# Will this change to a Trainium2 kernel pass its check?

The kernel runs 3 model parts in a row (siglip, confl, internlm) on the 8 cores of one Trainium2 chip. It is written with Tile and Bass and kept as a source tree under src/, which a build step joins into one file. The check builds it, runs it in the instruction-level simulator with the race detector on, and compares the outputs with a reference. The source before the change passes.

## The change

~~~diff
--- a/src/common/outputs.py
+++ b/src/common/outputs.py
@@ -4,10 +4,9 @@
         out = full[256 * h : 256 * h + 256, w * g : w * g + w].rearrange("(u r i) w -> r u i w", u=2, r=8)
         part = src[32 * g : 32 * g + 32, :].rearrange_multi_partition("(u i) w -> u i w", u=2)
         nc.gpsimd.remote_dma_broadcast_einops(out, part, remote_sem=sem, local_sem=s.sent, repeat="R u i w -> S R u i w")
-def send_blocks(nc, s, full, src, sem):
-    out = full.rearrange("(r i) (q w) -> r i q w", r=8, q=8)
+def send_blocks(nc, s, every, src, sem):
     part = src.rearrange_multi_partition("(q i) w -> q i w", q=8)
-    nc.gpsimd.remote_dma_broadcast_einops(out, part, remote_sem=sem, local_sem=s.sent, repeat="R q i w -> S R i q w")
+    nc.gpsimd.remote_dma_broadcast_einops(every, part, remote_sem=sem, local_sem=s.sent, repeat="R q i w -> S (R i) q w")
 def store(eng, out, full):
     view = lambda t: t.rearrange("(p r) c -> p (r c)", p=128)
     eng.dma_start(out=view(out), in_=view(full))
--- a/src/common/plan.py
+++ b/src/common/plan.py
@@ -23,6 +23,7 @@
                 ("recv0", [128, 2, 1152], BF), ("recv1", [128, 2, 1152], BF), ("hid0", [128, 5, 256], BF), ("hid1", [128, 5, 256], BF))
     yield chain(22528, 50176, ("h1", [128, 9, 512], BF), ("xnat", [128, 4, 1152], BF), ("xn1_0", [128, 1152], BF), ("xn1_1", [128, 1152], BF),
                 ("st1", [128, 4, 3, 6], F), ("mv1", [128, 4, 2], F), ("nx1", [128, 2, 2], F), ("nw1", [128, 2, 2, 2], F), ("x64", [64, 1152], BF))
+    yield chain(50176, 55296, ("y2all", [128, 8, 256], BF))
     yield chain(55296, 67776, ("qT", [128, 2, 512], BF), ("kT", [128, 2, 512], BF), ("V", [128, 4, 144], BF), ("P", [128, 3, 512], BF),
                 ("PT", [128, 2, 512], BF), ("mixT", [128, 2, 512], BF), ("sm", [128, 4, 4], F))
     yield chain(67776, 86272, ("cs", [128, 2, 4, 32], BF), ("cexp", [128, 8, 128], BF), ("cosT", [128, 512], BF), ("sinT", [128, 512], BF), ("swap", [128, 128], BF),
@@ -42,6 +43,6 @@
     yield chain(128480, 144864, ("iw_qkv", [128, 16, 512], BF))
     yield chain(175584, SLAB, ("kTc", [128, 128, 128], BF), ("ics", [128, 2, 64], BF))
     yield chain(55296, 67776, ("rowS", [1, 5632], BF))
-    yield chain(191968, 208352, ("rowT", [1, 1920], BF))
+    yield chain(191968, 208352, ("rowT", [1, 1920], BF), ("sg_qkv", [128, 3, 9, 144], BF))
     yield chain(86272, 94464, ("normS", [128, 2, 288], BF), ("normL", [128, 8, 256], BF))
 
--- a/src/schedule.py
+++ b/src/schedule.py
@@ -16,8 +16,8 @@
 ACT = mybir.ActivationFunctionType
 BF = mybir.dt.bfloat16
 TAIL = "junk hI it1 it2 rot vN snew qb qI sT im isum iP iPb idiag iPT hall1 ident ident32 ics iw_qkv kTc xown recv0 sel selg brow st mv tot nw tmp0 normO gsum y1_0 y1_1"
-LAST = "vN idiag iPT v0 v1 v2 v3 mixI iw_o part0 recv0 perm y1_1 sel y2"
-LATER = "y2 mixI y1_0 hI it1 it2 rot vN snew qb qI sT im isum iP iPb idiag iPT".split()
+LAST = "vN idiag iPT v0 v1 v2 v3 mixI iw_o part0 recv0 perm y1_1 sel y2 y2all"
+LATER = "y2 y2all mixI y1_0 hI it1 it2 rot vN snew qb qI sT im isum iP iPb idiag iPT".split()
 def prologue(nc, a, s, stream, ins, vs, vc, vt):
     splan.vectors(vs, ins)
     vectors.load(nc.scalar, vs, a["rowS"], s.vec_in)
@@ -163,7 +163,7 @@
         a.place(table)
     s, stream = Sems(tc), Stream(tc)
     vs, vc, vt = vectors.Vectors(), vectors.Columns(), vectors.Vectors()
-    full = [nc.dram_tensor(f"full{i}", list(o.shape), BF) for i, o in enumerate(outs)]
+    full = [nc.dram_tensor(f"full{i}", list(o.shape), BF) for i, o in enumerate(outs[0:2])]
     with tc.tile_critical(name="blocks", done={(s.fin, 1): a.listed(None, range(8), LATER) + [full[0][:, :]]}):
         prologue(nc, a, s, stream, ins, vs, vc, vt)
         later_loads(nc, a, s, stream, ins)
@@ -178,13 +178,13 @@
             nc.sync.wait_ge(sem, n)
         nc.sync.nop().then_inc(s.fin1, 1)
     outputs.store(nc.sync, outs[1], full[1])
-    with tc.tile_critical(name="last", done={(s.fin2, 1): a.listed(LAST, (0, 1, 2, 3, 5, 6)) + [full[2][:, :]]}):
+    with tc.tile_critical(name="last", done={(s.fin2, 1): a.listed(LAST, (0, 1, 2, 3, 5, 6))}):
         mix.values(nc, a, s, stream)
         mix.project(nc, a, s, stream)
         mix.collect(nc, a, s, 7)
-        outputs.send_blocks(nc, s, full[2], a["y2"][:, :], s.last)
+        outputs.send_blocks(nc, s, a["y2all"][:, :, :], a["y2"][:, :], s.last)
         nc.gpsimd.wait_ge(s.sent, 16 * (1 + 24 + 12 + 16 + 1 + 1))
         nc.gpsimd.wait_ge(s.last, 16)
         nc.gpsimd.nop().then_inc(s.fin2, 1)
-    outputs.store(nc.sync, outs[2], full[2])
+    nc.sync.dma_start(out=outs[2][:, :], in_=a["y2all"][:, :, :].rearrange("p q w -> p (q w)"))
 
--- a/src/siglip/layer.py
+++ b/src/siglip/layer.py
@@ -4,23 +4,23 @@
 from src.siglip.config import D, DH, EPS, FF, K, W
 ACT = mybir.ActivationFunctionType
 def start(nc, a, s, stream, rows, finish):
-    qkv.fold(nc, a, s, stream)
     for pair in range(2):
         for j in range(2):
             entry.statistics(nc, a, 2 * pair + j, stream.at(plan.X0 + 2 * pair + j))
         entry.normalize(nc, a, s, pair)
         if pair == 0:
-            qkv.scale(nc, a, s, 0)
+            qkv.scale(nc, a, s, stream, 0)
         for j in range(2):
             entry.turn(nc, a, s, 2 * pair + j)
             entry.keep(nc, a, s, 2 * pair + j)
         if pair == 0:
-            qkv.scale_k(nc, a, s)
+            qkv.scale_k(nc, a, s, stream)
             finish()
-            qkv.biases(nc, a, s, rows)
         else:
-            qkv.scale(nc, a, s, 2)
+            qkv.scale(nc, a, s, stream, 2)
         qkv.keys(nc, a, s, pair)
+    qkv.fold(nc, a, s, stream)
+    qkv.biases(nc, a, s, rows)
     qkv.keep(nc, a, s)
     qkv.values(nc, a, s)
     entry.residual(nc, a, s)
--- a/src/siglip/qkv.py
+++ b/src/siglip/qkv.py
@@ -5,7 +5,7 @@
 ACT = mybir.ActivationFunctionType
 BANKS = (4, 7, 5, 6)
 def fold(nc, a, s, stream):
-    t, w, ps, bias = nc.tensor, a["sw_qkv"], a.f32(4, 6), a["biasA"]
+    t, w, ps, bias = nc.tensor, a["sw_qkv"], a.f32(0, 6), a["biasA"]
     t.wait_ge(s.col_act, 1)
     for i in range(3):
         t.wait_ge(*stream.at(plan.WQ + i))
@@ -13,27 +13,25 @@
             out = ps[0:DH, 2 * i + hd : 2 * i + hd + 1]
             for c in range(K):
                 x = t.matmul(out, w[:, i, c, hd * DH : hd * DH + DH], bias[:, c : c + 1], start=c == 0, stop=c == K - 1, skip_group_check=True)
-        x.then_inc(s.fold_pe, 1)
-def scale(nc, a, s, i):
-    w = a["sw_qkv"][:, i, :, :]
+    x.then_inc(s.fold_pe, 1)
+def scale(nc, a, s, stream, i):
     nc.vector.wait_ge(s.col_act, 1)
-    nc.vector.wait_ge(s.fold_pe, i + 1)
-    nc.vector.tensor_tensor(w, w, a["gainA"][:, :].unsqueeze(2).broadcast_to([128, K, QKV]), ALU.mult).then_inc(s.fold_w, 1)
-def scale_k(nc, a, s):
-    nc.scalar.wait_ge(s.fold_pe, 2)
+    nc.vector.wait_ge(*stream.at(plan.WQ + i))
+    gain = a["gainA"][:, :].unsqueeze(2).broadcast_to([128, K, QKV])
+    nc.vector.tensor_tensor(a["sg_qkv"][:, i, :, :], a["sw_qkv"][:, i, :, :], gain, ALU.mult).then_inc(s.fold_w, 1)
+def scale_k(nc, a, s, stream):
+    nc.scalar.wait_ge(s.col_act, 1)
+    nc.scalar.wait_ge(*stream.at(plan.WK))
     for c in range(K):
-        w = a["sw_qkv"][:, 1, c, :]
-        x = nc.scalar.activation(w, w, ACT.Copy, scale=a["gainA"][:, c : c + 1])
+        x = nc.scalar.activation(a["sg_qkv"][:, 1, c, :], a["sw_qkv"][:, 1, c, :], ACT.Copy, scale=a["gainA"][:, c : c + 1])
     x.then_inc(s.fold_k, 1)
 def biases(nc, a, s, rows):
-    nc.vector.wait_ge(s.fold_pe, 3)
-    nc.vector.tensor_tensor(a["qkvb"][0:DH, :], a.f32(4, 6)[0:DH, :], rows[0:DH, 0:6], ALU.add).then_inc(s.fold_dve, 1)
+    nc.vector.wait_ge(s.fold_pe, 1)
+    nc.vector.tensor_tensor(a["qkvb"][0:DH, :], a.f32(0, 6)[0:DH, :], rows[0:DH, 0:6], ALU.add).then_inc(s.fold_dve, 1)
 def keys(nc, a, s, h):
-    t, h1, w = nc.tensor, a["h1"], a["sw_qkv"]
+    t, h1, w = nc.tensor, a["h1"], a["sg_qkv"]
     t.wait_ge(s.n1_act, 2 * h + 2)
     t.wait_ge(s.n1_evd, 2 * h + 2)
-    if not h:
-        t.wait_ge(s.fold_dve, 1)
     for g in range(4):
         i, hd = g // 2, g % 2
         t.wait_ge(*((s.fold_w, 1), (s.fold_k, 1))[i])
@@ -46,14 +44,16 @@
         i, hd = g // 2, g % 2
         ps, b = a.f32(BANKS[g])[0:DH, :], a["qkvb"][0:DH, g : g + 1]
         if i:
+            nc.scalar.wait_ge(s.fold_dve, 1)
             nc.scalar.wait_ge(s.qk_pe, 5 + g)
             nc.scalar.activation(a["kT"][0:DH, hd, :], ps, ACT.Identity, bias=b).then_inc(s.qk_act, 1)
         else:
             nc.vector.wait_ge(s.qk_pe, 5 + g)
             nc.vector.tensor_scalar(a["qT"][0:DH, hd, :], ps, b, SCALE, ALU.add, ALU.mult).then_inc(s.qk_dve, 1)
 def values(nc, a, s):
-    t, h1, w = nc.tensor, a["h1"], a["sw_qkv"]
+    t, h1, w = nc.tensor, a["h1"], a["sg_qkv"]
     t.wait_ge(s.fold_w, 2)
+    t.wait_ge(s.fold_dve, 1)
     for u in range(4):
         ps = a.f32(u, QKV)
         for c in range(K):
~~~

## Review

The change moves the scaled SigLIP weights into a new tile sg_qkv, moves the bias fold to PSUM bank 0, and replaces full[2] with y2all. This look at src/common/plan.py asks which tiles share the byte ranges given to sg_qkv and y2all.

~~~text
$ cat -n src/common/plan.py | sed -n '1,60p'
1	from concourse import mybir
2	BF, F = mybir.dt.bfloat16, mybir.dt.float32
3	SLAB = 208896
4	def chain(o, end, *items):
5	    out = {}
6	    for name, shape, dtype in items:
7	        n = 4 if dtype == F else 2
8	        for s in shape[1:]:
9	            n *= s
10	        out[name] = (o, shape, dtype)
11	        o += -(-n // 32) * 32
12	    assert o <= end, (items[0][0], o, end)
13	    return out
14	def tables():
15	    yield chain(0, 2176, ("ident", [128, 128], BF), ("sel", [128, 2, 32], BF), ("gsum", [128, 128], F), ("selg", [4, 128], BF), ("perm", [128, 128], BF),
16	                ("fold", [128, 32], F), ("ident32", [128, 128], F), ("junk", [128, 8], F))
17	    yield chain(2176, 11072, ("biasA", [128, 9], BF), ("gainA", [128, 9], F), ("colC", [128, 96], BF), ("vecS", [128, 64], F), ("vecC", [128, 96], F), ("taps", [128, 15], F),
18	                ("brow", [4, 8, 288], BF), ("qkvb", [128, 6], F))
19	    yield chain(11072, 22528, ("xown", [128, 2, 288], F), ("xn0", [128, 288], BF), ("xn1", [128, 288], BF), ("tmp0", [128, 288], F), ("tmp1", [128, 288], F),
20	                ("normO", [128, 2, 256], BF), ("hsend0", [128, 288], BF), ("hsend1", [128, 288], BF), ("st", [128, 2, 6], F),
21	                ("mv", [128, 2, 2], F), ("tot", [128, 2, 4], F), ("nw", [128, 2, 2, 4], F), ("y0_0", [128, 288], BF), ("y0_1", [128, 288], BF), ("y1_0", [128, 256], BF), ("y1_1", [128, 256], BF), ("y2", [128, 256], BF))
22	    yield chain(22528, 55296, ("hall0", [128, 8, 288], BF), ("hall1", [128, 8, 288], BF), ("part0", [128, 2, 1152], BF), ("part1", [128, 2, 1152], BF),
23	                ("recv0", [128, 2, 1152], BF), ("recv1", [128, 2, 1152], BF), ("hid0", [128, 5, 256], BF), ("hid1", [128, 5, 256], BF))
24	    yield chain(22528, 50176, ("h1", [128, 9, 512], BF), ("xnat", [128, 4, 1152], BF), ("xn1_0", [128, 1152], BF), ("xn1_1", [128, 1152], BF),
25	                ("st1", [128, 4, 3, 6], F), ("mv1", [128, 4, 2], F), ("nx1", [128, 2, 2], F), ("nw1", [128, 2, 2, 2], F), ("x64", [64, 1152], BF))
26	    yield chain(55296, 67776, ("qT", [128, 2, 512], BF), ("kT", [128, 2, 512], BF), ("V", [128, 4, 144], BF), ("P", [128, 3, 512], BF),
27	                ("PT", [128, 2, 512], BF), ("mixT", [128, 2, 512], BF), ("sm", [128, 4, 4], F))
28	    yield chain(67776, 86272, ("cs", [128, 2, 4, 32], BF), ("cexp", [128, 8, 128], BF), ("cosT", [128, 512], BF), ("sinT", [128, 512], BF), ("swap", [128, 128], BF),
29	                ("diag", [128, 15, 128], BF), ("uT", [128, 526], BF), ("qraw", [128, 512], BF), ("kraw", [128, 512], BF), ("vraw", [128, 2, 256], BF), ("rt", [128, 2, 256], F),
30	                ("sig", [128, 2, 256], F), ("cst", [128, 4, 6], F), ("cmv", [128, 4, 2], F), ("csq", [128, 2, 4], F), ("ctot", [128, 2, 4], F), ("cstall", [128, 8, 8], F), ("cn", [128, 4, 128], BF))
31	    yield chain(67776, 86272, ("hI", [128, 8, 128], BF), ("it1", [128, 384], F), ("it2", [128, 384], F), ("rot", [128, 384], F), ("vN", [128, 128], BF),
32	                ("snew", [128, 2], F), ("qb", [128, 256], BF), ("qI", [128, 128, 2], BF), ("sT", [128, 256], F), ("im", [128, 4], F), ("isum", [128, 8], F),
33	                ("iP", [128, 2, 128], F), ("iPb", [128, 2, 128], BF), ("idiag", [128, 2, 128], BF), ("iPT", [128, 128, 2], BF), ("mixI", [128, 256], BF))
34	    yield chain(77536, 86272, ("rowL", [4, 10, 256], BF))
35	    yield chain(94880, 128480, ("sw_qkv", [128, 3, 9, 144], BF), ("sw_o", [72, 2, 1152], BF), ("sw_up", [128, 9, 538], BF), ("sw_down", [128, 5, 1152], BF))
36	    yield chain(94464, 102656, ("v0", [128, 32, 128], BF))
37	    yield chain(144864, 153056, ("v1", [128, 32, 128], BF))
38	    yield chain(102656, 110848, ("iw_o", [128, 2, 2048], BF))
39	    yield chain(112096, 128480, ("v2", [128, 32, 128], BF), ("v3", [128, 32, 128], BF))
40	    yield chain(128480, 175584, ("cw_f1up", [128, 8, 512], BF), ("cw_f1down", [128, 4, 1024], BF), ("cw_qkv", [128, 3, 8, 128], BF), ("cw_o", [128, 1, 1024], BF),
41	                ("cw_pw1", [128, 2, 8, 128], BF), ("cw_pw2", [128, 1, 1024], BF), ("cw_f2up", [128, 8, 512], BF), ("cw_f2down", [128, 4, 1024], BF))
42	    yield chain(128480, 144864, ("iw_qkv", [128, 16, 512], BF))
43	    yield chain(175584, SLAB, ("kTc", [128, 128, 128], BF), ("ics", [128, 2, 64], BF))
44	    yield chain(55296, 67776, ("rowS", [1, 5632], BF))
45	    yield chain(191968, 208352, ("rowT", [1, 1920], BF))
46	    yield chain(86272, 94464, ("normS", [128, 2, 288], BF), ("normL", [128, 8, 256], BF))
~~~

With 3840 bytes of rowT first, sg_qkv (7776 bytes) takes 195808 to 203584, inside kTc (175584 to 208352). y2all takes 50176 to 54272, over hid0 (50176 to 52736) and part of hid1 (52736 to 55296). This look at src/schedule.py asks when kTc is loaded and behind which waits.

~~~text
$ cat -n src/schedule.py | sed -n '14,90p'
14	from src.siglip import layer as siglip
15	from src.siglip import plan as splan
16	ACT = mybir.ActivationFunctionType
17	BF = mybir.dt.bfloat16
18	TAIL = "junk hI it1 it2 rot vN snew qb qI sT im isum iP iPb idiag iPT hall1 ident ident32 ics iw_qkv kTc xown recv0 sel selg brow st mv tot nw tmp0 normO gsum y1_0 y1_1"
19	LAST = "vN idiag iPT v0 v1 v2 v3 mixI iw_o part0 recv0 perm y1_1 sel y2"
20	LATER = "y2 mixI y1_0 hI it1 it2 rot vN snew qb qI sT im isum iP iPb idiag iPT".split()
21	def prologue(nc, a, s, stream, ins, vs, vc, vt):
22	    splan.vectors(vs, ins)
23	    vectors.load(nc.scalar, vs, a["rowS"], s.vec_in)
24	    splan.load(nc, a, stream, ins)
25	    consts.make(nc, a, s)
26	    splan.load_rest(nc, a, stream, ins)
27	    pid = nc.sync.partition_id()
28	    cplan.load(nc, a, stream, ins, pid)
29	    cplan.vectors(vc, vt, ins, pid)
30	    iplan.vectors(vc, ins)
31	    vectors.load(nc.sync, vt, a["rowT"], s.vec_in3)
32	    vectors.load_columns(nc.sync, vc, a["colC"], s.vec_in2)
33	    iplan.keys(nc, a, stream, ins, 0)
34	    nc.tensor.wait_ge(s.con_dve, 1)
35	    ps, loaded = a.f32(7, vs.w), (s.vec_in, 16 * len(vs.loads))
36	    vectors.columns(nc, a, vs, a["rowS"], ps, loaded, s.vec_pe, slice(0, 18))
37	    nc.scalar.wait_ge(s.vec_pe, 1)
38	    nc.scalar.copy(a["biasA"][:, :], ps[:, 0:9])
39	    nc.scalar.copy(a["gainA"][:, :], ps[:, 9:18]).then_inc(s.col_act, 1)
40	    entry.residual_load(nc, a, s, ins, nc.gpsimd.partition_id())
41	    nc.tensor.wait_ge(s.col_act, 1)
42	    vectors.columns(nc, a, vs, a["rowS"], ps, loaded, s.vec_pe, slice(18, None))
43	def later_loads(nc, a, s, stream, ins):
44	    nc.sync.wait_ge(s.gat[1], 48)
45	    nc.sync.wait_ge(s.vec_pe, 3)
46	    iplan.keys(nc, a, stream, ins, 1)
47	    iplan.weights(nc, a, stream, ins)
48	    iplan.last(nc, a, stream, ins)
49	    nc.sync.wait_ge(s.dn_pe, 40)
50	    nc.sync.wait_ge(s.gat[1], 64)
51	    iplan.values(nc, a, stream, ins)
52	def blocks(nc, a, s, stream, vs, vc, vt, full):
53	    S, C = (lambda n: a["vecS"][:, vs.col[n] :]), (lambda n: a["vecC"][:, vc.col[n] :])
54	    C1 = lambda n: C(n)[:, 0:1]
55	    key = lambda c: keys.chunk(nc, a, s, stream, c, (4, 7))
56	    got = lambda h, k, row, factor: chain.collect(nc, a, s, h, k, cplan.ROW[row][1], factor, stream.at(cplan.ROW[row][0]))
57	    take = lambda h: chain.handover(nc, a, s, h, 1, 288, stream.at(splan.BD))
58	    go = lambda h, k, n: chain.settle(nc, a, s, h, k, n)
59	    out = lambda h, k: own.launch(nc, a, s, h, k, 256)
60	    def finish():
61	        vectors.keep(nc, a.f32(7, vs.w), a["vecS"][:, 0 : vs.w], (s.vec_pe, 2), s.vec_dve)
62	        for eng in (nc.scalar, nc.vector, nc.tensor):
63	            eng.wait_ge(s.vec_dve, 1)
64	    siglip.start(nc, a, s, stream, S("b_q"), finish)
65	    siglip.mixes(nc, a, s, stream)
66	    table(nc, a, ACT.Gelu_apprx_tanh, 0)
67	    sgo = lambda h: siglip.settle(nc, a, s, h)
68	    up_bias = a["vecS"][:, vs.col["b_up"] : vs.col["b_up"] + 4], S("b_up_t")
69	    siglip.up(nc, a, s, stream, 0, up_bias, {1: lambda: siglip.collect(nc, a, s, stream, 1), 2: lambda: sgo(1), 4: lambda: own.launch(nc, a, s, 1, 0, 288)})
70	    nc.tensor.wait_ge(s.at_x, 4)
71	    vectors.columns(nc, a, vt, a["rowT"], a.f32(4, 15), (s.vec_in3, 16), s.vec_pe)
72	    vectors.keep(nc, a.f32(4, 15), a["taps"][:, :], (s.vec_pe, 3), s.vec_dve)
73	    vectors.keep(nc, a["colC"][:, 0 : vc.w], a["vecC"][:, 0 : vc.w], (s.vec_in2, 16 * len(vc.loads)), s.vec_dve)
74	    for eng in (nc.scalar, nc.vector):
75	        eng.wait_ge(s.vec_dve, 3)
76	    tables.expand(nc, a, s, stream, a["taps"])
77	    siglip.down(nc, a, s, stream, 0, {})
78	    nc.tensor.wait_ge(s.vec_dve, 3)
79	    tables.norms(nc, a, s, stream)
80	    nc.vector.wait_ge(s.tab_act, 7)
81	    siglip.up(nc, a, s, stream, 1, up_bias, {2: lambda: take(0), 4: lambda: go(0, 1, 0)})
82	    siglip.down(nc, a, s, stream, 1, {1: lambda: out(0, 1)})
83	    table(nc, a, ACT.Silu, 1)
84	    nc.tensor.wait_ge(s.tab_act, 7)
85	    tables.turn(nc, a, s)
86	    up1 = lambda h, hooks: ff.up(nc, a, s, stream, h, "f1", 10 + 4 * h, 2, C("b_f1up"), cplan.F1UP, hooks)
87	    down1 = lambda h, hooks: ff.down(nc, a, s, stream, h, "f1", 10 + 4 * h, (24 + 4 * h, 18 + 4 * h, 6), cplan.F1DOWN, hooks)
88	    up1(0, {0: lambda: take(1), 1: lambda: go(1, 1, 0)})
89	    down1(0, {0: lambda: out(1, 1)})
90	    nc.tensor.wait_ge(s.tab_dve, 3)
~~~

The prologue calls iplan.keys with index 0 at line 33; index 1 follows waits on s.gat[1] 48 and s.vec_pe 3 at lines 44 to 46. Hazards: kTc halves loading over sg_qkv, remote y2all over hid0 and hid1, bank 0 sharing, and lost waits in keys. This grep asks where kTc, hid tiles, gat, last and the fold semaphores appear.

~~~text
$ grep -rnE 'kTc|"hid|hid\{|\.gat\b|s\.last\b|fold_|qkv\.|sw_qkv|def keys' src
src/schedule.py:18:TAIL = "junk hI it1 it2 rot vN snew qb qI sT im isum iP iPb idiag iPT hall1 ident ident32 ics iw_qkv kTc xown recv0 sel selg brow st mv tot nw tmp0 normO gsum y1_0 y1_1"
src/schedule.py:44:    nc.sync.wait_ge(s.gat[1], 48)
src/schedule.py:50:    nc.sync.wait_ge(s.gat[1], 64)
src/schedule.py:94:    cqkv.project(nc, a, s, stream, 0, 3, (26, 6), C1, lambda: got(1, 2, "b_f1down", 0.5))
src/schedule.py:97:    cqkv.rotate(nc, a, s, 0)
src/schedule.py:98:    cqkv.project(nc, a, s, stream, 1, 3, (26, 6), C1)
src/schedule.py:100:    cqkv.rotate(nc, a, s, 1)
src/schedule.py:116:    iqkv.fold(nc, a, s, stream, C("ilm_g0"), 0)
src/schedule.py:118:    iqkv.fold(nc, a, s, stream, C("ilm_g1"), 1)
src/schedule.py:145:    nc.gpsimd.wait_ge(s.gat[1], 96)
src/schedule.py:149:    iqkv.project(nc, a, s, 6, got)
src/schedule.py:152:    iqkv.rotate(nc, a, s, stream)
src/schedule.py:171:        for sem, n in ((s.gat[1], 96), (s.y_dve, 3), (s.yout0, 16 * 8), (s.il_dve, 1), (s.dn_act, 42), (s.dn_dve, 14), (s.up_act, 26), *(stream.at(iplan.ISIN + c) for c in range(5))):
src/schedule.py:185:        outputs.send_blocks(nc, s, full[2], a["y2"][:, :], s.last)
src/schedule.py:187:        nc.gpsimd.wait_ge(s.last, 16)
src/internlm/spread.py:29:    exchange.gather(nc, s, a["hall1"][:, :, 0:256], a["hsend1"][:, 0:256], s.gat[1])
src/internlm/plan.py:9:def keys(nc, a, stream, ins, part):
src/internlm/plan.py:12:        stream.load(nc.sync, KEYS + c, a["kTc"][:, KB * c : KB * c + KB, :], src[:, KB * c : KB * c + KB, :])
src/internlm/scores.py:12:        x = t.matmul(out[:, b, :], a["kTc"][:, b, :], a["qI"][:, b, :], start=b == 0, stop=b == B - 1, skip_group_check=True)
src/internlm/qkv.py:18:    v.wait_ge(s.gat[1], ARRIVE * arrived)
src/internlm/qkv.py:19:    nc.scalar.wait_ge(s.gat[1], ARRIVE * arrived)
src/internlm/keys.py:11:            x = t.transpose(ps[:, b * 128 : b * 128 + 128], a["kTc"][:, GROUP * n + b, :], a["ident"][:, :])
src/internlm/keys.py:14:        nc.scalar.copy(a["kTc"][:, GROUP * n : GROUP * n + GROUP, :].rearrange("p b s -> p (b s)"), ps).then_inc(s.kt_act, 1)
src/common/mlp.py:6:    t, hall, hid = nc.tensor, a[f"hall{h}"], a[f"hid{h}"]
src/common/mlp.py:7:    t.wait_ge(s.gat[h], ARRIVE * arrived)
src/common/plan.py:23:                ("recv0", [128, 2, 1152], BF), ("recv1", [128, 2, 1152], BF), ("hid0", [128, 5, 256], BF), ("hid1", [128, 5, 256], BF))
src/common/plan.py:35:    yield chain(94880, 128480, ("sw_qkv", [128, 3, 9, 144], BF), ("sw_o", [72, 2, 1152], BF), ("sw_up", [128, 9, 538], BF), ("sw_down", [128, 5, 1152], BF))
src/common/plan.py:43:    yield chain(175584, SLAB, ("kTc", [128, 128, 128], BF), ("ics", [128, 2, 64], BF))
src/common/own.py:51:    exchange.gather(nc, s, a[f"hall{h}"][:, :, 0:W], a[f"hsend{h}"][:, 0:W], s.gat[h])
src/common/own.py:52:    nc.gpsimd.wait_ge(s.gat[h], ARRIVE * (k + 1))
src/common/sems.py:6:sent kt_pe kt_act il_pe il_dve il_act il_sq fold_dve il_fold fold_pe fold_w fold_k hand_pe y_dve""".split()
src/common/sems.py:17:        self.gat, self.sct = (self.gat0, self.gat1), ((self.sct00, self.sct01), (self.sct10, self.sct11))
src/confl/ff.py:9:    lhs = lambda m, u: a[f"hid{h}"][:, m, u * 128 : u * 128 + 128]
src/confl/conv.py:14:    t.wait_ge(s.gat[h], ARRIVE * arrived)
src/confl/qkv.py:12:    t.wait_ge(s.gat[h], ARRIVE * arrived)
src/siglip/layer.py:7:    qkv.fold(nc, a, s, stream)
src/siglip/layer.py:13:            qkv.scale(nc, a, s, 0)
src/siglip/layer.py:18:            qkv.scale_k(nc, a, s)
src/siglip/layer.py:20:            qkv.biases(nc, a, s, rows)
src/siglip/layer.py:22:            qkv.scale(nc, a, s, 2)
(61 lines in all)
~~~

The grep pointed to src/internlm/plan.py lines 9 to 12 for the loads of kTc and to src/internlm/keys.py for its transposes; it cut 21 of 61 lines. This look asks which kTc blocks the call with index 0 loads and which the call with index 1 loads.

~~~text
$ cat -n src/internlm/plan.py | sed -n '1,45p'
1	KEYS = 42
2	W = KEYS + 8
3	WO, ICOS, ISIN = range(W + 6, W + 9)
4	VALS = W + 9
5	KB, VB = 16, 32
6	def vectors(vec, ins):
7	    for t in range(2):
8	        vec.add(f"ilm_g{t}", ins["internlm_g_a"][1024 * t : 1024 * t + 1024], 8)
9	def keys(nc, a, stream, ins, part):
10	    src = ins["internlm_k_past"].rearrange("b k s e -> s (b k) e")
11	    for c in range(4 * part, 4 * part + 4):
12	        stream.load(nc.sync, KEYS + c, a["kTc"][:, KB * c : KB * c + KB, :], src[:, KB * c : KB * c + KB, :])
13	def values(nc, a, stream, ins):
14	    src = ins["internlm_v_past"].rearrange("b k s e -> s (b k) e")
15	    for c in range(4):
16	        stream.load(nc.sync, VALS + c, a[f"v{c}"][:, :, :], src[:, VB * c : VB * c + VB, :])
17	def weights(nc, a, stream, ins):
18	    lo, i = 0, W
19	    for n in ("w_q", "w_k", "w_v"):
20	        w = ins[f"internlm_{n}"]
21	        for t in range(2):
22	            out = a["iw_qkv"][:, 8 * t : 8 * t + 8, lo : lo + w.shape[1]]
23	            stream.load(nc.sync, i, out, w[1024 * t : 1024 * t + 1024, :].rearrange("(p c) n -> p c n", c=8))
24	            i += 1
25	        lo += w.shape[1]
26	def last(nc, a, stream, ins):
27	    stream.load(nc.sync, WO, a["iw_o"][:, :, :], ins["internlm_w_o"].rearrange("(g p) n -> p g n", p=128))
28	    for i, n in ((ICOS, "cos"), (ISIN, "sin")):
29	        stream.load(nc.sync, i, a["ics"][:, i - ICOS, :], ins[f"internlm_{n}"].broadcast_to([128, 64]))
~~~

This look at src/siglip/qkv.py asks which PSUM banks and waits keys, keep and values use around the moved fold.

~~~text
$ cat -n src/siglip/qkv.py | sed -n '1,75p'
1	from concourse import mybir
2	from src.siglip import plan
3	from src.siglip.config import DH, HEADS, K, QKV, SCALE
4	ALU = mybir.AluOpType
5	ACT = mybir.ActivationFunctionType
6	BANKS = (4, 7, 5, 6)
7	def fold(nc, a, s, stream):
8	    t, w, ps, bias = nc.tensor, a["sw_qkv"], a.f32(4, 6), a["biasA"]
9	    t.wait_ge(s.col_act, 1)
10	    for i in range(3):
11	        t.wait_ge(*stream.at(plan.WQ + i))
12	        for hd in range(HEADS):
13	            out = ps[0:DH, 2 * i + hd : 2 * i + hd + 1]
14	            for c in range(K):
15	                x = t.matmul(out, w[:, i, c, hd * DH : hd * DH + DH], bias[:, c : c + 1], start=c == 0, stop=c == K - 1, skip_group_check=True)
16	        x.then_inc(s.fold_pe, 1)
17	def scale(nc, a, s, i):
18	    w = a["sw_qkv"][:, i, :, :]
19	    nc.vector.wait_ge(s.col_act, 1)
20	    nc.vector.wait_ge(s.fold_pe, i + 1)
21	    nc.vector.tensor_tensor(w, w, a["gainA"][:, :].unsqueeze(2).broadcast_to([128, K, QKV]), ALU.mult).then_inc(s.fold_w, 1)
22	def scale_k(nc, a, s):
23	    nc.scalar.wait_ge(s.fold_pe, 2)
24	    for c in range(K):
25	        w = a["sw_qkv"][:, 1, c, :]
26	        x = nc.scalar.activation(w, w, ACT.Copy, scale=a["gainA"][:, c : c + 1])
27	    x.then_inc(s.fold_k, 1)
28	def biases(nc, a, s, rows):
29	    nc.vector.wait_ge(s.fold_pe, 3)
30	    nc.vector.tensor_tensor(a["qkvb"][0:DH, :], a.f32(4, 6)[0:DH, :], rows[0:DH, 0:6], ALU.add).then_inc(s.fold_dve, 1)
31	def keys(nc, a, s, h):
32	    t, h1, w = nc.tensor, a["h1"], a["sw_qkv"]
33	    t.wait_ge(s.n1_act, 2 * h + 2)
34	    t.wait_ge(s.n1_evd, 2 * h + 2)
35	    if not h:
36	        t.wait_ge(s.fold_dve, 1)
37	    for g in range(4):
38	        i, hd = g // 2, g % 2
39	        t.wait_ge(*((s.fold_w, 1), (s.fold_k, 1))[i])
40	        ps = a.f32(BANKS[g])[0:DH, h * 256 : h * 256 + 256]
41	        for c in range(K):
42	            x = t.matmul(ps, w[:, i, c, hd * DH : hd * DH + DH], h1[:, c, h * 256 : h * 256 + 256], start=c == 0, stop=c == K - 1, skip_group_check=True)
43	        x.then_inc(s.qk_pe, 1)
44	def keep(nc, a, s):
45	    for g in range(4):
46	        i, hd = g // 2, g % 2
47	        ps, b = a.f32(BANKS[g])[0:DH, :], a["qkvb"][0:DH, g : g + 1]
48	        if i:
49	            nc.scalar.wait_ge(s.qk_pe, 5 + g)
50	            nc.scalar.activation(a["kT"][0:DH, hd, :], ps, ACT.Identity, bias=b).then_inc(s.qk_act, 1)
51	        else:
52	            nc.vector.wait_ge(s.qk_pe, 5 + g)
53	            nc.vector.tensor_scalar(a["qT"][0:DH, hd, :], ps, b, SCALE, ALU.add, ALU.mult).then_inc(s.qk_dve, 1)
54	def values(nc, a, s):
55	    t, h1, w = nc.tensor, a["h1"], a["sw_qkv"]
56	    t.wait_ge(s.fold_w, 2)
57	    for u in range(4):
58	        ps = a.f32(u, QKV)
59	        for c in range(K):
60	            x = t.matmul(ps, h1[:, c, u * 128 : u * 128 + 128], w[:, 2, c, :], start=c == 0, stop=c == K - 1)
61	        x.then_inc(s.v_pe, 1)
62	        eng, sem = ((nc.scalar, s.v_act), (nc.vector, s.v_dve))[u % 2]
63	        eng.wait_ge(s.v_pe, u + 1)
64	        (eng.tensor_copy if u % 2 else eng.copy)(a["V"][:, u, 0:QKV], ps).then_inc(sem, 1)
~~~

iplan.keys index 1 loads blocks 64 to 127, bytes 191968 to 208352, so only that load covers sg_qkv; index 0 ends at 191968. values and the moved fold share bank 0, and the vector branch of keep loses the cover that the fold_dve wait in keys gave its read of qkvb. This look asks how the later criticals declare their tiles.

~~~text
$ cat -n src/schedule.py | sed -n '124,192p'
124	        conv.project(nc, a, s, stream, h, (40 + 4 * j, 30 + 2 * j, 10 + 2 * j), {})
125	    nc.tensor.wait_ge(s.cv_dve, 4)
126	    key(5)
127	    got(1, 4, "b_pw2", 1.0)
128	    go(1, 4, 3)
129	    out(1, 4)
130	    for c in range(6, 8):
131	        key(c)
132	    up2 = lambda j, h, hooks: ff.up(nc, a, s, stream, h, "f2", 18 + 4 * j, 5, C("b_f2up"), cplan.F2UP, hooks)
133	    down2 = lambda j, h, hooks: ff.down(nc, a, s, stream, h, "f2", 18 + 4 * j, (48 + 4 * j, 34 + 4 * j, 14), cplan.F2DOWN, hooks)
134	    up2(0, 1, {0: lambda: got(0, 4, "b_pw2", 1.0), 1: lambda: go(0, 4, 3), 3: lambda: out(0, 4)})
135	    down2(0, 1, {})
136	    up2(1, 0, {3: lambda: got(1, 5, "b_f2down", 0.5)})
137	    def last_norm():
138	        own.average(nc, a, s, 1, 5)
139	        chain.final(nc, a, s, 1, 5)
140	        spread.square(nc, a, s)
141	    def last_spread():
142	        spread.average(nc, a, s, 11)
143	        spread.normalize(nc, a, s)
144	    down2(1, 0, {0: last_norm, 2: last_spread, "last": lambda: spread.launch(nc, a, s)})
145	    nc.gpsimd.wait_ge(s.gat[1], 96)
146	def tail(nc, a, s, stream, full):
147	    got = lambda: chain.collect(nc, a, s, 0, 5, cplan.ROW["b_f2down"][1], 0.5, stream.at(cplan.B_F2))
148	    outputs.send(nc, s, full[1], a["y1_1"][:, :], 1, s.yout1)
149	    iqkv.project(nc, a, s, 6, got)
150	    table(nc, a, ACT.Exp, 5)
151	    own.average(nc, a, s, 0, 5)
152	    iqkv.rotate(nc, a, s, stream)
153	    chain.final(nc, a, s, 0, 5)
154	    nc.gpsimd.wait_ge(s.y_dve, 4)
155	    outputs.send(nc, s, full[1], a["y1_0"][:, :], 0, s.yout1)
156	    scores.cached(nc, a, s)
157	    scores.softmax(nc, a, s)
158	def run(tc, ins, outs):
159	    nc = tc.nc
160	    ins = {n: t[(slice(None),) * len(t.shape)] for n, t in ins.items()}
161	    a = Arena(nc, plan.SLAB)
162	    for table in plan.tables():
163	        a.place(table)
164	    s, stream = Sems(tc), Stream(tc)
165	    vs, vc, vt = vectors.Vectors(), vectors.Columns(), vectors.Vectors()
166	    full = [nc.dram_tensor(f"full{i}", list(o.shape), BF) for i, o in enumerate(outs)]
167	    with tc.tile_critical(name="blocks", done={(s.fin, 1): a.listed(None, range(8), LATER) + [full[0][:, :]]}):
168	        prologue(nc, a, s, stream, ins, vs, vc, vt)
169	        later_loads(nc, a, s, stream, ins)
170	        blocks(nc, a, s, stream, vs, vc, vt, full)
171	        for sem, n in ((s.gat[1], 96), (s.y_dve, 3), (s.yout0, 16 * 8), (s.il_dve, 1), (s.dn_act, 42), (s.dn_dve, 14), (s.up_act, 26), *(stream.at(iplan.ISIN + c) for c in range(5))):
172	            nc.sync.wait_ge(sem, n)
173	        nc.sync.nop().then_inc(s.fin, 1)
174	    outputs.store(nc.sync, outs[0], full[0])
175	    with tc.tile_critical(name="tail", done={(s.fin1, 1): a.listed(TAIL, (0, 1, 2, 3, 4, 5)) + [full[1][:, :]]}):
176	        tail(nc, a, s, stream, full)
177	        for sem, n in ((s.il_dve, 7), (s.yout1, 16 * 8)):
178	            nc.sync.wait_ge(sem, n)
179	        nc.sync.nop().then_inc(s.fin1, 1)
180	    outputs.store(nc.sync, outs[1], full[1])
181	    with tc.tile_critical(name="last", done={(s.fin2, 1): a.listed(LAST, (0, 1, 2, 3, 5, 6)) + [full[2][:, :]]}):
182	        mix.values(nc, a, s, stream)
183	        mix.project(nc, a, s, stream)
184	        mix.collect(nc, a, s, 7)
185	        outputs.send_blocks(nc, s, full[2], a["y2"][:, :], s.last)
186	        nc.gpsimd.wait_ge(s.sent, 16 * (1 + 24 + 12 + 16 + 1 + 1))
187	        nc.gpsimd.wait_ge(s.last, 16)
188	        nc.gpsimd.nop().then_inc(s.fin2, 1)
189	    outputs.store(nc.sync, outs[2], full[2])
~~~

The moved fold uses bank 0, which entry.turn may also use. This look at src/siglip/entry.py, likely the home of turn, asks which banks turn and keep use, what n1_act and n1_evd count, and whether vector reads follow vector writes without a wait.

~~~text
$ cat -n src/siglip/entry.py | sed -n '1,75p'
1	from concourse import bass, mybir
2	from src.common.rsqrt import rsqrt
3	from src.siglip import plan
4	from src.siglip.config import EPS, K, W
5	ALU = mybir.AluOpType
6	CUT = 5
7	def statistics(nc, a, t, loaded):
8	    v, x, st = nc.vector, a["xnat"][:, t, :], a["st1"][:, t, :, :]
9	    v.wait_ge(*loaded)
10	    for i in range(3):
11	        v.bn_stats(st[:, i, :], x[:, i * 384 : i * 384 + 384])
12	    v.drain()
13	    v.bn_aggr(a["mv1"][:, t, :], st)
14	def normalize(nc, a, s, pair):
15	    v, mv, nx = nc.vector, a["mv1"], a["nx1"][:, pair, :]
16	    v.drain()
17	    v.tensor_scalar(nx, mv[:, 2 * pair : 2 * pair + 2, 1], -1.0, -EPS, ALU.mult, ALU.add)
18	    r = rsqrt(v, nx, a["nw1"][:, pair, :, :])
19	    v.drain()
20	    for j in range(2):
21	        t = 2 * pair + j
22	        if pair:
23	            v.wait_ge(s.n1_pe, 2 * j + 2)
24	        v.tensor_scalar(a[f"xn1_{j}"][:, :], a["xnat"][:, t, :], mv[:, t, 0:1], r[:, j : j + 1], ALU.subtract, ALU.mult).then_inc(s.n1_dve, 1)
25	def turn(nc, a, s, t):
26	    p, xn = nc.tensor, a[f"xn1_{t % 2}"][:, :].rearrange("r (p c) -> r c p", c=K)
27	    p.wait_ge(s.n1_dve, t + 1)
28	    for first, last, b, sem in ((0, CUT, 0, s.n1_act), (CUT, K, 2, s.n1_evd)):
29	        if t > 1:
30	            p.wait_ge(sem, t - 1)
31	        for c in range(first, last):
32	            o = (c - first) * 128
33	            i = p.transpose(a.b16(b + t % 2)[:, o : o + 128], xn[:, c, :], a["ident"][:, :])
34	        i.then_inc(s.n1_pe, 1)
35	def keep(nc, a, s, t):
36	    out = a["h1"][:, :, t * 128 : t * 128 + 128]
37	    view = lambda b, n: a.b16(b + t % 2)[:, 0 : n * 128].rearrange("p (c t) -> p c t", c=n)
38	    nc.scalar.wait_ge(s.n1_pe, 2 * t + 1)
39	    nc.scalar.copy(out[:, 0:CUT, :], view(0, CUT)).then_inc(s.n1_act, 1)
40	    nc.vector.wait_ge(s.n1_pe, 2 * t + 2)
41	    nc.vector.tensor_copy(out[:, CUT:K, :], view(2, K - CUT)).then_inc(s.n1_evd, 1)
42	def residual_load(nc, a, s, ins, pid):
43	    for t in range(4):
44	        nc.gpsimd.dma_start(out=a["x64"][16 * t : 16 * t + 16, :], in_=ins["siglip_x"][bass.ds(pid * 16 + 128 * t, 16), :]).then_inc(s.res_in, 16)
45	def residual(nc, a, s):
46	    nc.tensor.wait_ge(s.res_in, 64)
47	    nc.tensor.wait_ge(s.qk_act, 2)
48	    for h in range(2):
49	        ps, r = a.f32(5 + h, W), slice(32 * h, 32 * h + 32)
50	        for g in range(4):
51	            i = nc.tensor.matmul(ps[32 * g : 32 * g + 32, :], a["ident"][r, r], a["x64"][r, W * g : W * g + W], start=True, stop=True, skip_group_check=True)
52	        i.then_inc(s.res_pe, 1)
53	        nc.scalar.wait_ge(s.res_pe, h + 1)
54	        nc.scalar.copy(a["xown"][:, h, 0:W], ps).then_inc(s.res_act, 1)
~~~

Stream, the arena's place and listed, exchange.gather and the remote broadcast have only been seen in use so far, and scale now waits on stream.at directly. This grep asks how the stream forms its waits and which broadcasts use which pattern.

~~~text
$ grep -rnE 'def (place|listed|at|load|gather|f32|__getitem__|__init__|send_|project|collect|values|scatter)\b|tile\(|remote_dma|repeat=|ARRIVE =|alloc_sem|return \(?self\.|tile_pool|sems\[|self\.\w+ = ' src/common
src/common/tokens.py:3:def tile(hall, c, u):
src/common/outputs.py:6:        nc.gpsimd.remote_dma_broadcast_einops(out, part, remote_sem=sem, local_sem=s.sent, repeat="R u i w -> S R u i w")
src/common/outputs.py:10:    nc.gpsimd.remote_dma_broadcast_einops(out, part, remote_sem=sem, local_sem=s.sent, repeat="R q i w -> S R i q w")
src/common/arena.py:7:    def __init__(self, nc, nbytes):
src/common/arena.py:8:        self.nc = nc
src/common/arena.py:10:        self.base, self.nbytes = nc.lookup_mloc(slab).addr, nbytes
src/common/arena.py:11:        self.t = {}
src/common/arena.py:12:        self.bank = [nc.alloc_psum_tensor(f"bank{i}", [128, 512], F32) for i in range(BANKS)]
src/common/arena.py:13:    def place(self, table):
src/common/arena.py:19:    def listed(self, names, banks, without=()):
src/common/arena.py:22:    def __getitem__(self, name):
src/common/arena.py:23:        return self.t[name]
src/common/arena.py:24:    def f32(self, i, n=512):
src/common/arena.py:25:        return self.bank[i][:, 0:n]
src/common/arena.py:27:        return self.bank[i][:, :].bitcast(BF16)[:, 0:n]
src/common/stream.py:3:    def __init__(self, tc):
src/common/stream.py:4:        self.ring = [tc.alloc_semaphore(f"load{i}") for i in range(RING)]
src/common/stream.py:5:    def at(self, i):
src/common/stream.py:6:        return self.ring[i % RING], 16 * (i // RING + 1)
src/common/stream.py:7:    def load(self, eng, i, out, in_):
src/common/vectors.py:2:    def __init__(self):
src/common/vectors.py:3:        self.n, self.w, self.col, self.loads, self.cuts = 0, 0, {}, [], []
src/common/vectors.py:15:    def __init__(self):
src/common/vectors.py:16:        self.w, self.col, self.loads = 0, {}, []
src/common/vectors.py:24:def load(eng, vec, row, sem):
src/common/exchange.py:1:ARRIVE = 16
src/common/exchange.py:2:def gather(nc, s, out, src, sem):
src/common/exchange.py:3:    return nc.gpsimd.remote_dma_broadcast_einops(out, src, remote_sem=sem, local_sem=s.sent, repeat="R p f -> S p R f")
src/common/exchange.py:4:def scatter(nc, s, out, src, sem):
src/common/exchange.py:5:    return nc.gpsimd.remote_dma_broadcast_einops(out, src, remote_sem=sem, local_sem=s.sent, rearrange="R (S i) u f -> S (R i) u f")
src/common/sems.py:10:    def __init__(self, tc):
src/common/sems.py:12:            setattr(self, n, tc.alloc_semaphore(n))
src/common/sems.py:14:            setattr(self, n, [tc.alloc_semaphore(f"{n}{h}") for h in range(2)])
src/common/sems.py:16:            setattr(self, n, tc.alloc_semaphore(n, fresh=True))
src/common/sems.py:17:        self.gat, self.sct = (self.gat0, self.gat1), ((self.sct00, self.sct01), (self.sct10, self.sct11))
~~~

entry.py shows turn in banks 0 to 3 (b 0 or 2 plus t % 2), evacuated under n1_act and n1_evd 4, which keys waits for before the moved fold. statistics and normalize put v.drain() between vector writes and vector reads. This grep asks what docs/ says of drain and same-engine order.

~~~text
$ grep -rnE 'drain|same.engine|semaphore race|[Rr]ace detector' docs
(library or docs, not printed)
~~~

src/common/stream.py line 6 maps load i to a ring semaphore and a count of 16 per lap. This look asks whether a reused ring semaphore can rise past a late wait of fold or scale unordered.

~~~text
$ cat -n src/common/stream.py | sed -n '1,15p'
1	RING = 16
2	class Stream:
3	    def __init__(self, tc):
4	        self.ring = [tc.alloc_semaphore(f"load{i}") for i in range(RING)]
5	    def at(self, i):
6	        return self.ring[i % RING], 16 * (i // RING + 1)
7	    def load(self, eng, i, out, in_):
8	        if i >= RING:
9	            eng.wait_ge(self.ring[i % RING], 16 * (i // RING))
10	        eng.dma_start(out=out, in_=in_).then_inc(self.ring[i % RING], 16)
~~~

The remote write into y2all overlaps hid0 and part of hid1 on the receiving cores, so the order of every core's last hid read before its part in the last exchange decides it. This grep in src/internlm/mix.py asks which waits and exchanges precede the final send.

~~~text
$ grep -rnE . src/internlm/mix.py
1:from src.common import exchange
2:from src.common.exchange import ARRIVE
3:from src.internlm import plan
4:from src.internlm.config import B
5:def values(nc, a, s, stream):
6:    t, ps = nc.tensor, a.f32(5, 256)
7:    out = ps.rearrange("p (g b) -> p b g", g=2)
8:    t.matmul(ps, a["vN"][:, :], a["idiag"][:, :, :].rearrange("p g b -> p (g b)"), start=True, stop=False, skip_group_check=True)
9:    t.wait_ge(s.il_dve, 7)
10:    for b in range(B):
11:        part, c = divmod(b, plan.VB)
12:        if c == 0:
13:            t.wait_ge(*stream.at(plan.VALS + part))
14:        x = t.matmul(out[:, b, :], a[f"v{part}"][:, c, :], a["iPT"][:, b, :], start=False, stop=b == B - 1, skip_group_check=True)
15:    x.then_inc(s.il_pe, 1)
16:    nc.vector.wait_ge(s.il_pe, 7)
17:    nc.vector.tensor_copy(a["mixI"][:, :], ps).then_inc(s.il_dve, 1)
18:def project(nc, a, s, stream):
19:    t, part = nc.tensor, flat(a["part0"])
20:    t.wait_ge(*stream.at(plan.WO))
21:    t.wait_ge(s.il_dve, 8)
22:    for n, bank in enumerate((0, 1, 2, 3)):
23:        for g in range(2):
24:            x = t.matmul(a.f32(bank), a["mixI"][:, g * 128 : g * 128 + 128], a["iw_o"][:, g, n * 512 : n * 512 + 512], start=g == 0, stop=g == 1)
25:        x.then_inc(s.il_pe, 1)
26:        eng, sem = ((nc.scalar, s.il_act), (nc.vector, s.il_dve))[n % 2]
27:        eng.wait_ge(s.il_pe, 8 + n)
28:        (eng.tensor_copy if n % 2 else eng.copy)(part[:, n * 512 : n * 512 + 512], a.f32(bank)).then_inc(sem, 1)
29:    nc.gpsimd.wait_ge(s.il_act, 5)
30:    nc.gpsimd.wait_ge(s.il_dve, 10)
31:    exchange.scatter(nc, s, flat(a["recv0"]).unsqueeze(1), part.unsqueeze(1), s.sct[0][0])
32:def flat(t):
33:    return t.rearrange("p u f -> p (u f)")[:, 0:2048]
34:def collect(nc, a, s, arrived):
35:    t, ps, recv = nc.tensor, a.f32(6, 256), flat(a["recv0"])
36:    t.matmul(ps, a["perm"][:, :], a["y1_1"][:, :], start=True, stop=False, skip_group_check=True)
37:    t.wait_ge(s.sct[0][0], ARRIVE * arrived)
38:    for z in range(2):
39:        for g in range(4):
40:            x = t.matmul(ps[32 * g : 32 * g + 32, :], a["sel"][:, z, :], recv[:, (2 * g + z) * 256 : (2 * g + z) * 256 + 256], start=False, stop=z == 1, skip_group_check=True)
(44 lines in all)
~~~

mix.py lines 29 to 40 put each core's scatter after its project and the sum behind sct[0][0], so hid reads likely precede y2all. The grep of docs/ pointed to engines/02-vector-engine.md lines 325 to 354 on exposed vector pairs. Does its rule report the unwaited biases-to-keep read of qkvb?

~~~text
$ cat -n docs/trainium-docs/engines/02-vector-engine.md | sed -n '318,375p'
(library or docs, not printed)
~~~

The lines on held and exposed pairs did not show the detector's rule for a read after write; line 325 of that page reports a stale value, measured on trn2 in the default relaxed ordering mode, for a [P,1] result of tensor_reduce that the very next vector instruction takes as its per-partition scalar with no semaphore between the two. Between biases and the first tensor_scalar of keep stand no drain and no wait for fold_dve's count on vector, only the wait for qk_pe 5, which counts matmuls issued before the moved fold. Does the check report that pair on qkvb?

## Verdict

1. The change moves fold and biases behind keys(1), scales into sg_qkv, and receives the last blocks in y2all.
2. Vector order, qkvb: biases writes it and keep's tensor_scalar reads it as a pointer scalar. Before, keys(0) waited for fold_dve 1 before the matmuls counted in qk_pe, so keep's wait for qk_pe 5 covered the write. Now keys has no such wait, and fold_pe 1 comes after qk_pe 8 on the tensor engine, so that wait is already met. The fold_dve wait that the change adds to keep is on scalar. Existing entry.py lines 12 and 16 drain between a vector write and the vector read that follows it. This fires, likely as a data race.
3. sg_qkv, 195808 to 203584, lies in kTc blocks loaded by keys part 1 (from 191968). schedule.py line 45 waits for vec_pe 3, issued on tensor after values: closed.
4. Bank 0: turn's readers are covered by keys(1) through n1_act 4 and n1_evd 4; values waits for fold_dve 1: closed.
5. y2all, 50176 to 54272, overlaps hid0 and hid1. mix.py lines 31 and 37 put an exchange before the send: likely closed.
6. Stream waits: load gates each ring lap (stream.py line 9), but WQ's index was not read. Broadcast into SBUF and the listing of tiles were not read in the library: open, weighed lower.

Forecast: data race.

## The check

~~~text
tile_stack_siglip_confl_internlm.py: 37 modules, 1341 lines
E   concourse.bass_interp.WorkerRaceCondition: Worker process crashed during simulation: 1 (exit code 1), 2 (exit code 1), 3 (exit code 1), 4 (exit code 1), 5 (exit code 1), 6 (exit code 1), 7 (exit code 1), 8 (exit code 1)
E   Worker 1 raised bass_rust.RaceCondition: Single-core race (core 0)
E   READ(timed_kernel/qkvb_109) without proper synchronization with prior op WRITE(timed_kernel/qkvb_109) which is DVE instruction #55, but this READ is only synchronized with DVE instructions through #53.
E   Prior Instruction I-702 : DVE TensorTensor wait:S[fold_pe]>=1 out=[dt.float32@timed_kernel/qkvb_109_set:[[6, 72], [1, 6]]] in=[dt.float32@bank0_set:[[512, 72], [1, 6]], dt.float32@timed_kernel/vecS_105_set+18:[[64, 72], [1, 6]]] op=AluOpType.add  update:S[fold_dve]++1 layer=timed_kernel
E   Current Instruction I-704 : DVE TensorScalarPtr wait:S[qk_pe]>=5 out=[dt.bfloat16@timed_kernel/qT_145_set:[[1024, 72], [1, 512]]] in=[dt.float32@bank4_set:[[512, 72], [1, 512]], dt.float32@timed_kernel/qkvb_109_set:[[6, 72], [1, 1]], 0.11785113] op0=AluOpType.add reverse0=False op1=AluOpType.mult reverse1=False apply_transpose=False is_tensor_scalar_addr=False is_scalar_tensor_tensor=False is_tensor_tensor_scan=False negate_second_output=False  update:S[qk_dve]++1 layer=timed_kernel
E   Prior WRITE AP: PhysicalAccessPattern(ap=[[6, 72], [1, 6]], offset=0, dtype=dt.float32, dynamic_ap_info=None, memref='timed_kernel/qkvb_109', memsetref='timed_kernel/qkvb_109_set', shape_register=None, bass_ap=None)
E   Current READ AP: PhysicalAccessPattern(ap=[[6, 72], [1, 1]], offset=0, dtype=dt.float32, dynamic_ap_info=None, memref='timed_kernel/qkvb_109', memsetref='timed_kernel/qkvb_109_set', shape_register=None, bass_ap=None)
E   Shadow view of prior WRITE:377
E   Shadow view of current READ:400
E   Prior Instruction Traceback:
E     File "test_sim_stack_siglip_confl_internlm.py", line 1161, in test_tile_stack_siglip_confl_internlm
E       _rtest()
E     File "test_sim_stack_siglip_confl_internlm.py", line 867, in test_tile_stack_siglip_confl_internlm
E       _ret = tile_stack_siglip_confl_internlm_kernel(tc, ins, outs)
E     File "src/main.py:6, in tile_stack_siglip_confl_internlm_kernel
E       schedule__run(tc, ins, outs)
E     File "src/schedule.py:170, in schedule__run
E       schedule__blocks(nc, a, s, stream, vs, vc, vt, full)
E     File "src/schedule.py:64, in schedule__blocks
E       siglip_layer__start(nc, a, s, stream, S("b_q"), finish)
E     File "src/siglip/layer.py:23, in siglip_layer__start
E       siglip_qkv__biases(nc, a, s, rows)
E     File "src/siglip/qkv.py:30, in siglip_qkv__biases
E       nc.vector.tensor_tensor(a["qkvb"][0:siglip_config__DH, :], a.f32(0, 6)[0:siglip_config__DH, :], rows[0:siglip_config__DH, 0:6], siglip_qkv__ALU.add).then_inc(s.fold_dve, 1)
E   Current Instruction Traceback:
E     File "test_sim_stack_siglip_confl_internlm.py", line 1161, in test_tile_stack_siglip_confl_internlm
E       _rtest()
E     File "test_sim_stack_siglip_confl_internlm.py", line 867, in test_tile_stack_siglip_confl_internlm
E       _ret = tile_stack_siglip_confl_internlm_kernel(tc, ins, outs)
E     File "src/main.py:6, in tile_stack_siglip_confl_internlm_kernel
E       schedule__run(tc, ins, outs)
E     File "src/schedule.py:170, in schedule__run
E       schedule__blocks(nc, a, s, stream, vs, vc, vt, full)
E     File "src/schedule.py:64, in schedule__blocks
E       siglip_layer__start(nc, a, s, stream, S("b_q"), finish)
E     File "src/siglip/layer.py:24, in siglip_layer__start
E       siglip_qkv__keep(nc, a, s)
E     File "src/siglip/qkv.py:52, in siglip_qkv__keep
E       nc.vector.tensor_scalar(a["qT"][0:siglip_config__DH, hd, :], ps, b, siglip_config__SCALE, siglip_qkv__ALU.add, siglip_qkv__ALU.mult).then_inc(s.qk_dve, 1)
E   caused by RuntimeError: in instruction I-704: OpDebugInfo(OpDebugInfoData { op_name: None, tensorizer_id: None, filename: Some("tile_stack_siglip_confl_internlm.py"), lineno: Some(1052), bass_funcname: Some("siglip_qkv__keep"), kernel_name: Some("test_tile_stack_siglip_confl_internlm:timed_kernel"), 
E   (The other workers' errors are in this exception's `raised`, and on stderr.)
1 failed
~~~

## Finding the cause

The message answers the question: I-704, the tensor_scalar of keep, reads qkvb with DVE order known through #53 while biases wrote it as #55. This grep over src/ asks which lines read qkvb and which wait for fold_dve, so that each reader can be matched to a wait.

~~~text
$ grep -rnE 'qkvb|fold_dve' src
src/common/plan.py:18:                ("brow", [4, 8, 288], BF), ("qkvb", [128, 6], F))
src/common/sems.py:6:sent kt_pe kt_act il_pe il_dve il_act il_sq fold_dve il_fold fold_pe fold_w fold_k hand_pe y_dve""".split()
src/siglip/layer.py:32:    bias = lambda hd: a["qkvb"][0:DH, 4 + hd : 5 + hd]
src/siglip/qkv.py:30:    nc.vector.tensor_tensor(a["qkvb"][0:DH, :], a.f32(0, 6)[0:DH, :], rows[0:DH, 0:6], ALU.add).then_inc(s.fold_dve, 1)
src/siglip/qkv.py:45:        ps, b = a.f32(BANKS[g])[0:DH, :], a["qkvb"][0:DH, g : g + 1]
src/siglip/qkv.py:47:            nc.scalar.wait_ge(s.fold_dve, 1)
src/siglip/qkv.py:56:    t.wait_ge(s.fold_dve, 1)
~~~

qkvb is written at qkv.py line 30 and read at qkv.py line 45 and layer.py line 32; fold_dve is awaited at qkv.py lines 47 and 56, on scalar and tensor, so vector has no wait. This look asks behind which waits the layer.py columns are read.

~~~text
$ cat -n src/siglip/layer.py | sed -n '1,55p'
1	from concourse import mybir
2	from src.common import attention, exchange, mlp, own, vectors
3	from src.siglip import entry, plan, qkv
4	from src.siglip.config import D, DH, EPS, FF, K, W
5	ACT = mybir.ActivationFunctionType
6	def start(nc, a, s, stream, rows, finish):
7	    for pair in range(2):
8	        for j in range(2):
9	            entry.statistics(nc, a, 2 * pair + j, stream.at(plan.X0 + 2 * pair + j))
10	        entry.normalize(nc, a, s, pair)
11	        if pair == 0:
12	            qkv.scale(nc, a, s, stream, 0)
13	        for j in range(2):
14	            entry.turn(nc, a, s, 2 * pair + j)
15	            entry.keep(nc, a, s, 2 * pair + j)
16	        if pair == 0:
17	            qkv.scale_k(nc, a, s, stream)
18	            finish()
19	        else:
20	            qkv.scale(nc, a, s, stream, 2)
21	        qkv.keys(nc, a, s, pair)
22	    qkv.fold(nc, a, s, stream)
23	    qkv.biases(nc, a, s, rows)
24	    qkv.keep(nc, a, s)
25	    qkv.values(nc, a, s)
26	    entry.residual(nc, a, s)
27	def mixes(nc, a, s, stream):
28	    q = lambda hd, t: a["qT"][0:DH, hd, t * 128 : t * 128 + 128]
29	    k = lambda hd: a["kT"][0:DH, hd, :]
30	    v = lambda c, hd: a["V"][:, c, hd * DH : hd * DH + DH]
31	    mix = lambda hd, h: a["mixT"][0:DH, hd, h * 256 : h * 256 + 256]
32	    bias = lambda hd: a["qkvb"][0:DH, 4 + hd : 5 + hd]
33	    for sem in (s.qk_dve, s.qk_act, s.v_act, s.v_dve):
34	        nc.tensor.wait_ge(sem, 2)
35	    nc.gpsimd.wait_ge(s.v_pe, 4)
36	    exchange.credit(nc, s, s.free, *(a[n][:] for n in ("recv0", "recv1", "hall0", "hall1")))
37	    nc.gpsimd.wait_ge(s.free, exchange.ARRIVE)
38	    nc.vector.wait_ge(s.res_act, 2)
39	    nc.tensor.wait_ge(s.res_act, 2)
40	    vectors.spread(nc, a, (4, 7), a["brow"][:, 2:4, :], a["normS"], (stream.at(plan.GM), stream.at(plan.BM)), (s.tab_pe, 0), (s.tab_act, 0))
41	    nc.tensor.wait_ge(s.tab_act, 2)
42	    nc.vector.wait_ge(s.tab_act, 2)
43	    piece = lambda q: lambda: project(nc, a, s, stream, 0, {}, range(2 * q, 2 * q + 2))
44	    hooks = {5: piece(0), 6: piece(1), 7: piece(2), 8: lambda: collect(nc, a, s, stream, 0)}
45	    attention.run(nc, a, s, 0, q, k, v, mix, bias, DH, 0, hooks)
46	    project(nc, a, s, stream, 1, {0: lambda: settle(nc, a, s, 0), "last": lambda: own.launch(nc, a, s, 0, 0, W)})
47	def project(nc, a, s, stream, h, hooks, only=range(6)):
48	    lhs = lambda m, u: a["mixT"][0:DH, m, h * 256 + u * 128 : h * 256 + u * 128 + 128]
49	    ready = [(s.at_x, 2 * h + 1), (s.at_x, 2 * h + 2)]
50	    mlp.down(nc, a, s, h, (6 * h, 3 * h, 3 * h), D, lhs, [DH, DH], a["sw_o"], ready, stream.at(plan.WO), True, hooks, only)
51	def settle(nc, a, s, h):
52	    own.average(nc, a, s, h, 0)
53	    own.normalize(nc, a, s, h, 0, W, EPS, a["normS"][:, 0, :], a["normS"][:, 1, :])
54	def up(nc, a, s, stream, h, bias, hooks):
55	    cols = a["sw_up"][:, :, 0:512].rearrange("p c (q m) -> p c m q", m=4)
~~~

This look at the changed src/siglip/qkv.py asks what the vector branch of keep waits for and what values waits for after it.

~~~text
$ cat -n src/siglip/qkv.py | sed -n '28,66p'
28	def biases(nc, a, s, rows):
29	    nc.vector.wait_ge(s.fold_pe, 1)
30	    nc.vector.tensor_tensor(a["qkvb"][0:DH, :], a.f32(0, 6)[0:DH, :], rows[0:DH, 0:6], ALU.add).then_inc(s.fold_dve, 1)
31	def keys(nc, a, s, h):
32	    t, h1, w = nc.tensor, a["h1"], a["sg_qkv"]
33	    t.wait_ge(s.n1_act, 2 * h + 2)
34	    t.wait_ge(s.n1_evd, 2 * h + 2)
35	    for g in range(4):
36	        i, hd = g // 2, g % 2
37	        t.wait_ge(*((s.fold_w, 1), (s.fold_k, 1))[i])
38	        ps = a.f32(BANKS[g])[0:DH, h * 256 : h * 256 + 256]
39	        for c in range(K):
40	            x = t.matmul(ps, w[:, i, c, hd * DH : hd * DH + DH], h1[:, c, h * 256 : h * 256 + 256], start=c == 0, stop=c == K - 1, skip_group_check=True)
41	        x.then_inc(s.qk_pe, 1)
42	def keep(nc, a, s):
43	    for g in range(4):
44	        i, hd = g // 2, g % 2
45	        ps, b = a.f32(BANKS[g])[0:DH, :], a["qkvb"][0:DH, g : g + 1]
46	        if i:
47	            nc.scalar.wait_ge(s.fold_dve, 1)
48	            nc.scalar.wait_ge(s.qk_pe, 5 + g)
49	            nc.scalar.activation(a["kT"][0:DH, hd, :], ps, ACT.Identity, bias=b).then_inc(s.qk_act, 1)
50	        else:
51	            nc.vector.wait_ge(s.qk_pe, 5 + g)
52	            nc.vector.tensor_scalar(a["qT"][0:DH, hd, :], ps, b, SCALE, ALU.add, ALU.mult).then_inc(s.qk_dve, 1)
53	def values(nc, a, s):
54	    t, h1, w = nc.tensor, a["h1"], a["sg_qkv"]
55	    t.wait_ge(s.fold_w, 2)
56	    t.wait_ge(s.fold_dve, 1)
57	    for u in range(4):
58	        ps = a.f32(u, QKV)
59	        for c in range(K):
60	            x = t.matmul(ps, h1[:, c, u * 128 : u * 128 + 128], w[:, 2, c, :], start=c == 0, stop=c == K - 1)
61	        x.then_inc(s.v_pe, 1)
62	        eng, sem = ((nc.scalar, s.v_act), (nc.vector, s.v_dve))[u % 2]
63	        eng.wait_ge(s.v_pe, u + 1)
64	        (eng.tensor_copy if u % 2 else eng.copy)(a["V"][:, u, 0:QKV], ps).then_inc(sem, 1)
~~~

layer.py line 32 defines bias over qkvb and line 45 passes it to attention.run, after the waits on tensor of lines 33 and 34, qk_dve and v_dve among them; the engine of that read was not shown. values waits for fold_dve. Does the check pass once the vector branch of keep waits for fold_dve as well?

The message names a write and a read of qkvb on vector: tensor_tensor of biases (qkv.py line 30, DVE #55) and tensor_scalar of keep (line 52), synchronized only through #53. Before the change, keys(0) on tensor waited for fold_dve 1, so the wait for qk_pe 5 in keep also covered the write. The change removed that wait from keys and moved fold and biases behind both keys calls (layer.py lines 21 to 24). Now tensor has already counted qk_pe to 8 before fold_pe 1 releases biases, so the wait for qk_pe 5 at line 51 says nothing of the write. The change added a fold_dve wait to the scalar branch (line 47) and none to the vector branch.

~~~diff
--- a/src/siglip/qkv.py
+++ b/src/siglip/qkv.py
@@ -48,6 +48,7 @@
             nc.scalar.wait_ge(s.qk_pe, 5 + g)
             nc.scalar.activation(a["kT"][0:DH, hd, :], ps, ACT.Identity, bias=b).then_inc(s.qk_act, 1)
         else:
+            nc.vector.wait_ge(s.fold_dve, 1)
             nc.vector.wait_ge(s.qk_pe, 5 + g)
             nc.vector.tensor_scalar(a["qT"][0:DH, hd, :], ps, b, SCALE, ALU.add, ALU.mult).then_inc(s.qk_dve, 1)
 def values(nc, a, s):
~~~

The race on qkvb should go away, because the vector engine waits for the increment that biases makes on completion. No cycle arises, since biases stands ahead of keep on vector and depends on fold, which follows keys on tensor. The kernel likely passes; the send into y2all remains the less examined part.

~~~text
tile_stack_siglip_confl_internlm.py: 37 modules, 1342 lines
Relative error of output 0 in the simulator: 3.627e-03
Relative error of output 1 in the simulator: 4.877e-03
Relative error of output 2 in the simulator: 6.304e-03
1 passed
~~~

## Why

In src/siglip/qkv.py, biases writes qkvb on the vector engine and increments fold_dve; the vector branch of keep reads it in tensor_scalar. Before the change, keys(0) waited on tensor for fold_dve 1 ahead of its matmuls, so qk_pe 5, counted later by keys(1), also covered the write. The change dropped that wait and issued fold and biases after both keys calls, so qk_pe 5 no longer implied the write. The check raised RaceCondition on qkvb between these two instructions; a vector wait for fold_dve 1 in keep, added alone, made it pass.

In these runs, the vector read of qkvb failed behind a qk_pe count that did not depend on fold_dve, and held where that count followed a fold_dve wait or the vector branch of keep itself waited for fold_dve.

Read before the verdict: src/common/plan.py:1-60, src/schedule.py:14-90, src/internlm/plan.py:1-45, src/siglip/qkv.py:1-75, src/schedule.py:124-192, src/siglip/entry.py:1-75, src/common/stream.py:1-15, docs/trainium-docs/engines/02-vector-engine.md:318-375.
